# Will this change to a Trainium2 kernel pass its check?

The kernel runs 3 model parts in a row (dcn, ernie, nllbd) on the 8 cores of one Trainium2 chip. It is written with Tile and Bass and kept as a source tree under src/, which a build step joins into one file. The check builds it, runs it in the instruction-level simulator with the race detector on, and compares the outputs with a reference. The source before the change passes.

## The change

~~~diff
--- a/src/common/arena.py
+++ b/src/common/arena.py
@@ -15,7 +15,10 @@
                 assert name not in self.plan, name
                 self.plan[name] = entry
         self.check()
-        self.banks = {}
+        self.banks, self.now = {}, 0
+    def at(self, stage):
+        assert self.stage[stage] >= self.now, stage
+        self.now = self.stage[stage]
     def span(self, name):
         first, last, offset, shape, dtype = self.plan[name]
         return self.stage[first], self.stage[last], offset, offset + prod(shape[1:]) * SIZE[dtype]
@@ -28,6 +31,8 @@
                     break
                 assert a1 < b0 or b1 < a0, f"{name} and {other} share bytes from {low} in stages {max(a0, b0)}..{min(a1, b1)}"
     def __getitem__(self, name):
+        first, last = self.span(name)[:2]
+        assert first <= self.now <= last, f"{name} is used in stage {list(self.stage)[self.now]}"
         if name not in self.placed:
             _, _, offset, shape, dtype = self.plan[name]
             self.placed[name] = self.nc.alloc_sbuf_tensor_at(name, shape, dtype, offset=self.base + offset)
--- a/src/common/kernel.py
+++ b/src/common/kernel.py
@@ -12,6 +12,8 @@
         if chain not in self.line_sets:
             self.line_sets[chain] = {e: self.line(f"{chain}_{e}") for e in ENGINES}
         return Section(self, name, self.line_sets[chain], reads)
+    def at(self, stage):
+        self.arena.at(stage)
     def bank(self, i):
         return self.arena.bank(i)
     def __getitem__(self, name):
--- a/src/dcn/layers.py
+++ b/src/dcn/layers.py
@@ -53,6 +53,7 @@
     piece(3)
     norm.post(f, "R")
 def run(k, stream):
+    k.at("dcn")
     with k.section("dcn") as s:
         f = Flow(k, s)
         begin(f, stream)
--- a/src/dcn/output.py
+++ b/src/dcn/output.py
@@ -18,8 +18,10 @@
         for name in ("yB", "yE"):
             mark = added(k, s, name, banks)
         s.done(mark, k["tmp"], k["bias_sum"], *(k.bank(b) for b in banks))
-def interleave(t):
-    return t.rearrange("t (h p c) -> t h c p", p=128, c=4)
+def in_order(t):
+    return t.rearrange("t (h c p) -> t h p c", c=4, p=128)
+def by_feature(t):
+    return t.rearrange("t (h p c) -> t h p c", p=128, c=4)
 def rows_of_e(k, bank):
     nc, y = k.nc, k["yE"]
     with k.section("rows E", reads=["ident"]) as s:
@@ -28,7 +30,7 @@
             t = nc.tensor.transpose(out[:64, c * 128 : c * 128 + 128], y[:, c, :], k["ident"][:, :])
         turned = s.PE.mark(t)
         s.wait(k.act, turned)
-        copied = s.ACT.mark(nc.scalar.copy(interleave(k["rowsE"][:, :]), out[:64, :512].rearrange("t (h c p) -> t h c p", h=1, c=4)))
+        copied = s.ACT.mark(nc.scalar.copy(by_feature(k["rowsE"][:, :]), in_order(out[:64, :512])))
         s.done(turned, y)
         s.done(copied, bank, k["rowsE"])
 def store_e(k, root):
@@ -45,7 +47,7 @@
                 t = nc.tensor.transpose(out[:n, at : at + 128], y[:, 2 * pair + h, c * n : c * n + n], k["ident"][:, :])
         turned = s.PE.mark(t)
         s.wait(k.act, turned)
-        copied = s.ACT.mark(nc.scalar.copy(interleave(rows[:n, :]), out[:n, :].rearrange("t (h c p) -> t h c p", h=2, c=4)))
+        copied = s.ACT.mark(nc.scalar.copy(by_feature(rows[:n, :]), in_order(out[:n, :])))
         s.done(turned, y)
         s.done(copied, bank, rows)
     first = 256 + wave.first + n * pair
--- a/src/dcn/plan.py
+++ b/src/dcn/plan.py
@@ -12,18 +12,18 @@
             *each(both("x0", "h1a", "h1b"), STATE),
             *each(both("h2a", "h2b"), HALF),
             *each(both("statA"), [128, 2, 64], F32),
-            *each(both("statR"), [128, 2, 192], F32),
+            *each(both("statR"), [128, 2, 192], F32, "a_attn"),
             *each(["xb1", "xb2", "xb3", "xo1", "xo2", "sq"], STATE),
-            *each(["xf0", "xf1", "tmp"], STATE, F32),
-            *each(["rstd0"], [128, 256], F32),
-            *each(["bias_sum", "half_g"], [128, 4], F32),
+            *each(["xf0", "xf1", "tmp"], STATE, F32, "a_attn"),
+            *each(["rstd0"], [128, 256], F32, "a_attn"),
+            *each(["bias_sum", "half_g"], [128, 4], F32, "a_attn"),
         ),
         (150 * KB, *each(["xrows0", "xrows1"], [128, 1024])),
         (
             ROWS,
-            *each(["yE", "yA"], [128, 4, 64], last="a_qkv"),
-            *each(["yB"], [128, 4, 128], last="a_qkv"),
-            ("rowsE", "a_qkv", "a_attn", [64, 512], BF),
+            *each(["yE", "yA"], [128, 4, 64], last="a_o"),
+            *each(["yB"], [128, 4, 128], last="a_attn"),
+            ("rowsE", "a_o", "a_o", [64, 512], BF),
         ),
     )
 
--- a/src/ernie/plan.py
+++ b/src/ernie/plan.py
@@ -4,22 +4,22 @@
     return blocks(
         (
             W,
-            ("w_q", "dcn", "a_attn", [128, 8, 256], BF),
-            ("w_k", "dcn", "a_attn", [128, 8, 128], BF),
-            ("w_v", "dcn", "a_attn", [128, 8, 128], BF),
-            ("w_o", "dcn", "n_self", [128, 2, 1024], BF),
-            ("w_gate", "dcn", "n_cross", [128, 8, 384], BF),
-            ("w_up", "dcn", "n_cross", [128, 8, 384], BF),
-            ("w_down", "dcn", "n_mlp", [128, 3, 1024], BF),
+            ("w_q", "dcn", "a_mlp", [128, 8, 256], BF),
+            ("w_k", "dcn", "a_mlp", [128, 8, 128], BF),
+            ("w_v", "dcn", "a_mlp", [128, 8, 128], BF),
+            ("w_o", "a_qkv", "n_mlp", [128, 2, 1024], BF),
+            ("w_gate", "a_qkv", "b_mlp", [128, 8, 384], BF),
+            ("w_up", "a_qkv", "b_mlp", [128, 8, 384], BF),
+            ("w_down", "a_qkv", "b_down", [128, 3, 1024], BF),
         ),
         (
             KEEP,
             ("tab", "dcn", "a_o", [128, 2, 768], BF),
-            ("y_allA", "start", "n_cross", [128, 8, 256], BF),
-            ("y_allB", "dcn", "end", [128, 8, 512], BF),
+            ("y_allA", "start", "b_mlp", [128, 8, 256], BF),
+            ("y_allB", "a_attn", "b_down", [128, 8, 512], BF),
         ),
         (A_WORK, ("turn_rows", "start", "dcn", [128, 2, 6, 64], BF), ("turn_dup", "start", "dcn", [128, 2, 6, 64, 2], BF)),
-        (198 * KB, *((f"rows0_{i}", "a_o", "end", [128, 1024], BF) for i in range(2))),
+        (198 * KB, *((f"rows0_{i}", "b_o", "end", [128, 1024], BF) for i in range(2))),
         (
             0,
             ("root1B", "end", "end", [64, 8, 1024], BF),
@@ -30,84 +30,84 @@
     return blocks(
         (
             at(0),
-            ("kA", "a_qkv", "n_self", [128, 256], BF),
-            ("vA", "a_qkv", "n_self", [128, 2, 128], BF),
+            ("kA", "a_qkv", "n_cross", [128, 256], BF),
+            ("vA", "a_qkv", "n_cross", [128, 2, 128], BF),
             ("qA", "a_qkv", "a_attn", [128, 2, 256], BF),
             ("x0A", "a_qkv", "a_o", [128, 8, 32], BF),
             ("x1A", "a_o", "a_down", [128, 8, 32], F32),
-            ("partsA", "a_qkv", "a_down", [128, 8, 256], BF),
-            ("h2_allA", "a_attn", "a_mlp", [128, 8, 256], BF),
+            ("partsA", "a_attn", "a_down", [128, 8, 256], BF),
+            ("h2_allA", "a_o", "a_mlp", [128, 8, 256], BF),
         ),
         (
             at(12),
             ("sq_yA", "a_qkv", "a_qkv", [128, 8, 256], BF),
             ("rstdA", "a_qkv", "a_qkv", [128, 256], F32),
-            ("csA", "a_qkv", "a_qkv", [128, 2, 256], F32),
+            ("csA", "a_qkv", "a_qkv", [128, 2, 256], BF),
             ("rawA", "a_qkv", "a_qkv", [128, 3, 256], BF),
             ("vTA", "a_qkv", "a_qkv", [128, 256], BF),
-            ("prodA", "a_qkv", "a_qkv", [128, 6, 256], F32),
+            ("prodA", "a_qkv", "a_qkv", [128, 6, 256], BF),
         ),
         (
             at(12),
             ("pA", "a_attn", "a_attn", [128, 768], BF),
             ("pTA", "a_attn", "a_attn", [128, 768], BF),
             ("statA", "a_attn", "a_attn", [128, 2, 4], F32),
-            ("mixA", "a_attn", "a_o", [128, 2, 256], BF),
+            ("mixA", "a_attn", "a_attn", [128, 2, 256], BF),
         ),
         (
             at(17),
-            ("shareA", "a_o", "a_down", [128, 8, 8, 32], BF),
+            ("shareA", "a_attn", "a_mlp", [128, 8, 8, 32], BF),
             ("sqA", "a_o", "a_o", [128, 8, 32], BF),
             ("rA", "a_o", "a_o", [128, 32], F32),
-            ("h2A", "a_o", "a_mlp", [128, 8, 32], BF),
+            ("h2A", "a_o", "a_o", [128, 8, 32], BF),
             *((f"{n}A{i}", "a_mlp", "a_mlp", [128, 256], F32) for n in ("th", "g") for i in range(2)),
-            ("hidA", "a_mlp", "a_down", [128, 3, 256], BF),
+            ("hidA", "a_mlp", "a_mlp", [128, 3, 256], BF),
         ),
         (
             at(30),
-            ("y1A", "a_down", "n_self", [128, 8, 32], BF),
-            ("odd", "a_down", "n_self", [128, 8, 16], BF),
-            ("rows1A", "a_down", "end", [32, 1024], BF),
+            ("y1A", "a_down", "b_o", [128, 8, 32], BF),
+            ("odd", "a_down", "a_down", [128, 8, 16], BF),
+            ("rows1A", "a_down", "b_o", [32, 1024], BF),
         ),
     )
 def wave_b():
     at = lambda kb: B_WORK + int(kb * KB)
     return blocks(
-        (at(0), ("sq_yB", "a_attn", "a_attn", [128, 8, 512], BF)),
-        (at(0), ("shareB", "n_self", "end", [128, 8, 8, 64], BF)),
+        (at(0), ("sq_yB", "a_o", "a_o", [128, 8, 512], BF)),
+        (at(0), ("shareB", "n_mlp", "b_down", [128, 8, 8, 64], BF)),
         (
             at(8),
-            ("rstdB", "a_attn", "a_o", [128, 512], F32),
-            ("csB", "a_attn", "a_o", [128, 2, 512], F32),
-            *((f"rawB{i}", "a_attn", "a_o", [128, 512], BF) for i in range(3)),
-            ("prodB", "a_attn", "a_o", [128, 2, 512], F32),
+            ("rstdB", "a_o", "a_mlp", [128, 512], F32),
+            ("csB", "a_o", "a_mlp", [128, 2, 512], BF),
+            *((f"rawB{i}", "a_o", "a_mlp", [128, 512], BF) for i in range(3)),
+            ("prodB", "a_o", "a_mlp", [128, 2, 512], BF),
         ),
-        (at(8), ("partsB", "a_mlp", "end", [128, 8, 512], BF)),
+        (at(8), ("partsB", "n_mlp", "end", [128, 8, 512], BF)),
         (
             at(21),
-            ("qB", "a_attn", "n_self", [128, 2, 512], BF),
-            ("kB", "a_attn", "n_self", [128, 512], BF),
-            ("vTB", "a_attn", "a_o", [128, 512], BF),
-            ("vB", "a_attn", "n_self", [128, 4, 128], BF),
-            ("x0B", "a_attn", "n_cross", [128, 8, 64], BF),
-            *((f"{n}B{i}", "a_o", "n_self", [128, 768], BF) for n in ("p", "pT") for i in range(2)),
-            *((f"statB{i}", "a_o", "n_self", [128, 2], F32) for i in range(2)),
-            ("mixB", "a_o", "n_self", [128, 2, 512], BF),
+            ("qB", "a_o", "n_cross", [128, 2, 512], BF),
+            ("kB", "a_o", "n_cross", [128, 512], BF),
+            ("vTB", "a_o", "a_mlp", [128, 512], BF),
+            ("vB", "a_mlp", "n_cross", [128, 4, 128], BF),
+            ("x0B", "a_o", "b_o", [128, 8, 64], BF),
+            *((f"{n}B{i}", "a_down", "n_cross", [128, 768], BF) for n in ("p", "pT") for i in range(2)),
+            *((f"statB{i}", "a_down", "n_cross", [128, 2], F32) for i in range(2)),
+            ("mixB", "a_down", "n_mlp", [128, 2, 512], BF),
         ),
         (
             at(36),
-            ("h2_allB", "n_self", "n_mlp", [128, 8, 512], BF),
-            ("x1B", "n_self", "end", [128, 8, 64], F32),
-            ("sqB", "n_self", "n_cross", [128, 8, 64], BF),
-            ("rB", "n_self", "n_cross", [128, 64], F32),
+            ("h2_allB", "b_o", "b_mlp", [128, 8, 512], BF),
+            ("x1B", "b_o", "end", [128, 8, 64], F32),
+            ("sqB", "b_o", "b_o", [128, 8, 64], BF),
+            ("rB", "b_o", "b_o", [128, 64], F32),
         ),
         (
             at(21),
-            ("h2B", "n_cross", "n_cross", [128, 8, 64], BF),
+            ("h2B", "b_o", "b_o", [128, 8, 64], BF),
         ),
-        (at(27), *((f"{n}B{i}", "n_cross", "n_mlp", [128, 512], F32) for n in ("th", "g") for i in range(2))),
-        (at(22), ("hidB", "n_cross", "end", [128, 3, 512], BF)),
-        (at(16), ("y1B", "n_mlp", "end", [128, 8, 64], BF), ("rows1B", "n_mlp", "end", [64, 1024], BF)),
+        (at(27), *((f"{n}B{i}", "b_mlp", "b_mlp", [128, 512], F32) for n in ("th", "g") for i in range(2))),
+        (at(22), ("hidB", "b_mlp", "b_down", [128, 3, 512], BF)),
+        (at(16), ("y1B", "end", "end", [128, 8, 64], BF), ("rows1B", "end", "end", [64, 1024], BF)),
     )
 def plan():
     return weights() | wave_a() | wave_b()
--- a/src/ernie/tokens.py
+++ b/src/ernie/tokens.py
@@ -1,6 +1,7 @@
 from concourse import mybir
 from src.common import norm
 from src.common.arena import BF
+from src.dcn.output import by_feature, in_order
 ADD, MUL = mybir.AluOpType.add, mybir.AluOpType.mult
 F = mybir.ActivationFunctionType
 def sum_parts(k, w, s, bank):
@@ -46,8 +47,7 @@
             t = nc.tensor.transpose(turned[:n, c * 128 : c * 128 + 128], y1[:, c, :], k["ident"][:, :])
         ready = s.PE.mark(t)
         s.wait(k.act, ready)
-        view = lambda ap, order: ap.rearrange(order, h=2, c=4)
-        copied = s.ACT.mark(nc.scalar.copy(view(out[:, :], "t (h p c) -> t h c p"), view(turned[:n, :], "t (h c p) -> t h c p")))
+        copied = s.ACT.mark(nc.scalar.copy(by_feature(out[:, :]), in_order(turned[:n, :])))
         s.done(ready, y1)
         s.done(copied, bank, out)
 
--- a/src/nllbd/mlp.py
+++ b/src/nllbd/mlp.py
@@ -66,7 +66,7 @@
         s.done(copied, total, turned, y2T, rows)
 def order(k):
     with k.section("y2 order") as s:
-        out = k["y2out"][:, :].rearrange("t (h p c) -> t h c p", h=2, c=4)
-        source = k["root2"][:, :, :].rearrange("t (h c) p -> t h c p", h=2)
+        out = k["y2out"][:, :].rearrange("t (h p c) -> t h p c", h=2, c=4)
+        source = k["root2"][:, :, :].rearrange("t (h c) p -> t h p c", h=2)
         s.done(s.DVE.mark(k.nc.vector.tensor_copy(out, source)), k["y2out"], k["root2"])
 
--- a/src/nllbd/plan.py
+++ b/src/nllbd/plan.py
@@ -13,15 +13,15 @@
         ),
         (
             190 * KB,
-            ("mem_rows", "a_qkv", "a_o", [128, 3, 1024], BF),
+            ("mem_rows", "a_qkv", "n_self", [128, 3, 1024], BF),
         ),
-        (64 * KB, ("memT", "a_o", "n_self", [128, 8, 384], BF)),
+        (64 * KB, ("memT", "n_self", "n_cross", [128, 8, 384], BF)),
         (
             196 * KB,
-            ("n_ck", "a_qkv", "n_cross", [128, 384], BF),
-            ("n_cv", "a_qkv", "n_cross", [128, 3, 128], BF),
-            ("n_bias", "a_qkv", "n_mlp", [128, 8], F32),
-            ("n_q", "a_qkv", "n_cross", [128, 2, 96], BF),
+            ("n_ck", "n_cross", "n_cross", [128, 384], BF),
+            ("n_cv", "n_cross", "n_cross", [128, 3, 128], BF),
+            ("n_bias", "a_down", "n_mlp", [128, 8], F32),
+            ("n_q", "a_down", "n_cross", [128, 2, 96], BF),
         ),
         (
             155 * KB,
@@ -35,8 +35,8 @@
         ),
         (
             60 * KB,
-            ("x3_all", "a_down", "n_self", [128, 8, 128], BF),
-            ("n_mix_all", "n_self", "n_cross", [128, 8, 96], BF),
+            ("x3_all", "a_down", "n_mlp", [128, 8, 128], BF),
+            ("n_mix_all", "a_down", "n_cross", [128, 8, 96], BF),
         ),
         (
             167 * KB + 512,
@@ -50,7 +50,7 @@
         ),
         (
             144 * KB,
-            ("n_parts", "n_cross", "n_mlp", STATE, BF),
+            ("n_parts", "n_mlp", "n_mlp", STATE, BF),
             ("n_hid", "n_mlp", "n_mlp", [128, 4, 96], BF),
             ("n_part", "n_mlp", "n_mlp", STATE, BF),
             ("y2T", "n_mlp", "n_mlp", [128, 96], BF),
--- a/src/schedule.py
+++ b/src/schedule.py
@@ -14,7 +14,7 @@
 from src.nllbd import plan as nllbd_plan
 from src.nllbd import weights as nllbd_weights
 from src.nllbd.config import OWN, SHARED, V
-STAGES = ["start", "dcn", "a_qkv", "a_attn", "a_o", "a_mlp", "a_down", "n_self", "n_cross", "n_mlp", "end"]
+STAGES = "start dcn a_qkv a_attn a_o a_mlp a_down n_self n_cross n_mlp b_o b_mlp b_down end".split()
 TOTAL = 207 * 1024
 TABLES = "natural_log_exp_and_others"
 NLLB_CHUNKS = {"n_c": ("cq", "ck", "cv"), "n_qkv": ("q", "k", "v")}
@@ -34,36 +34,37 @@
     memory.fetch(k, k.sp)
     stream.issue("nllbd", chunks("n_c", "n_qkv", "n_o", "n_co", "n_up", "n_down"), 1)
 def between(k, stream, sums):
+    k.at("a_qkv")
     weights.fold(k, ["w_k", "w_v"], "ernie_g_a")
     own_tokens(k, stream.rank, A)
     stream_on(k, stream)
     project.scales(k, A, k.bank(3))
     output.join_rest(k, sums)
     project.wave_a(k, A)
+    project.values(k, A, k.bank(0))
+    k.at("a_attn")
+    attend_a.weights(k, A)
     with exchange.gather(k, k["y_allB"][:, :, :], "b") as send:
         output.add_rest(k, (4, 5))
         send(flat(k["yB"]))
-    root = k.nc.dram_tensor("root0", [8, 64, 512], BF)
-    with exchange.to_root(k, [root[:, :, :]], "r0") as send:
+def ernie(k, stream, beside):
+    with exchange.swap(k, k["partsA"][:, :, :], "a1") as send:
+        attend_a.mix(k, A)
+        share.all_of(k, A, "mix W_o A", "w_o", k["mixA"], (0, 1, 2, 3))
+        send(heads(k["shareA"]))
+    k.at("a_o")
+    root0 = k.nc.dram_tensor("root0", [8, 64, 512], BF)
+    with exchange.to_root(k, [root0[:, :, :]], "r0") as send:
         output.rows_of_e(k, k.bank(4))
         send([k["rowsE"][:, :]])
-    return root
-def ernie(k, stream, beside):
-    project.values(k, A, k.bank(0))
-    with exchange.swap(k, k["partsA"][:, :, :], "a1") as send:
-        attend_a.weights(k, A)
-        beside("scales p0")
-        attend_a.mix(k, A)
-        beside("p1")
-        share.all_of(k, A, "mix W_o A", "w_o", k["mixA"], (0, 1, 2, 3))
-        send(heads(k["shareA"]))
-    beside("p2 p3 turns fg v m1")
+    beside("p0 scales p1")
     with exchange.gather(k, k["h2_allA"][:, :, :], "a0") as send:
         tokens.out_residual(k, A, k.bank(0))
-        beside("s0")
+        beside("p2")
         tokens.out_norm(k, A, k.bank(1))
         send(flat(k["h2A"]))
-    beside("s1 s2 rA0")
+    k.at("a_mlp")
+    beside("fg p3 turns")
     with exchange.swap(k, k["partsA"][:, :, :], "a1") as send:
         for m in range(3):
             both = k.bank(m % 2)
@@ -72,71 +73,79 @@
         k.act.preload_act_table_set(TABLES)
         share.all_of(k, A, "hid W_down A", "w_down", k["hidA"], (0, 1, 0, 1))
         send(heads(k["shareA"]))
-    beside("s3 s4 s5 s6")
+    k.at("a_down")
+    beside("s0 s1 s2")
     with exchange.gather(k, k["x3_all"][:, :, :], "a0") as send:
         tokens.down_residual(k, A, k.bank(0))
         send(flat(k["odd"]))
-    beside("s7 s8 s9 o0 o1 o2 o3 o4 send_o")
-    root = k.nc.dram_tensor("root1A", [8, 32, 1024], BF)
-    with exchange.to_root(k, [root[:, :, :]], "r1a") as send:
-        tokens.rows(k, A, k.bank(1))
-        send([k["rows1A"][:, :]])
-    return root
-def nllbd(k, beside, root0, root1):
+    beside("v fq s3 s4")
+    return root0
+def nllbd(k, beside, root0):
     mixed, b_v = k["n_mix_all"][:, :, :], k["n_bias"][:, V : V + 1]
-    beside("fq")
+    k.at("n_self")
     state.start(k)
     state.centred(k, "xn0", 0, gathered=True)
     attend.own(k, (0, 1, 3))
     state.add_bias(k, "xn0", "nllbd_b_o")
     with exchange.gather(k, mixed, "a1") as send:
-        attend.attend(k, "self", k["n_k"], [k["n_v"][:, :]], 96, b_v, (0, 1), True, lambda: beside("x1"))
+        attend.attend(k, "self", k["n_k"], [k["n_v"][:, :]], 96, b_v, (0, 1), True, lambda: None)
         send(k["n_mix"][:, :])
-    beside("h2 send_h2 m2 fc rA1 rA2")
+    beside("s5 s6 m1")
     state.project(k, "xn0", "xn1", "n_o", (0, 1))
     state.centred(k, "xn1", 0)
+    k.at("n_cross")
+    beside("m2 fc")
     attend.cross_query(k, (3, 1))
     state.add_bias(k, "xn1", "nllbd_b_co")
     values = [k["n_cv"][:, i, :] for i in range(3)]
     with exchange.gather(k, mixed, "a0") as send:
-        attend.attend(k, "cross", k["n_ck"], values, 384, k.column["nllbd_b_cv"], (0, 1), False, lambda: beside("g0"))
+        attend.attend(k, "cross", k["n_ck"], values, 384, k.column["nllbd_b_cv"], (0, 1), False, lambda: None)
         send(k["n_mix"][:, :])
-    beside("u0 g1 a0 u1 g2 a1 u2")
-    for _ in exchange.on_root(k):
-        output.store_e(k, root0)
-        k.sp.dma_start(k.outs[1][0:256, :].rearrange("(r t) f -> r t f", r=8), root1[:, :, :])
+    beside("s7 s8 s9 fu")
     state.project(k, "xn1", "xn0", "n_co", (0, 1))
-    beside("a2 fu")
+    k.at("n_mlp")
     state.centred(k, "xn0", 0)
     with exchange.swap(k, k["n_parts"][:, :, :], "a1") as send:
         nllbd_mlp.up(k, (0, 3, 1))
         state.add_bias(k, "xn0", "nllbd_b_down")
         nllbd_mlp.share(k, "xn0", (0, 1))
         send(k["n_part"][:, :, :])
-    beside("d0 d1 d2 d3 d4 send_d")
+    beside("o0 o1 o2 o3 o4 send_o")
     root = k["root2"][:, :, :]
     with exchange.gather(k, root, "a0") as send:
         nllbd_mlp.finish(k, (0, 1))
         send(k["y2rows"][:, :])
-    beside("rA3 rB0 rB1")
     nllbd_mlp.order(k)
     k.sp.dma_start(k.outs[2][:, :], k["y2out"][:, :])
+    k.at("b_o")
+    beside("rA0 rA1 rA2 x1 h2 send_h2")
+    root1 = k.nc.dram_tensor("root1A", [8, 32, 1024], BF)
+    with exchange.to_root(k, [root1[:, :, :]], "r1a") as send:
+        tokens.rows(k, A, k.bank(1))
+        send([k["rows1A"][:, :]])
+    k.at("b_mlp")
+    beside("rA3 rB0 g0 u0 g1 a0 u1 g2 a1 u2 a2")
+    k.at("b_down")
+    beside("d0 d1 d2 d3 d4 send_d rB1 rB2 rB3")
+    k.at("end")
+    for _ in exchange.on_root(k):
+        output.store_e(k, root0)
+        k.sp.dma_start(k.outs[1][0:256, :].rearrange("(r t) f -> r t f", r=8), root1[:, :, :])
     beside("y1")
 def vectors(k):
     with k.section("turn v1", "side", ["ident"]) as s:
-        columns.turn(k, s, "v1", k.bank(3))
-        columns.turn(k, s, "v2", k.bank(2))
+        s.wait(k.pe, columns.turn(k, s, "v1", k.bank(3)))
+        columns.turn(k, s, "v2", k.bank(3))
     attend.clear(k)
 def other_pieces(k):
     folds = {"fc": "n_c", "fq": "n_qkv", "fu": "n_up"}
     pieces = {piece: lambda name=name: nllbd_weights.fold(k, name, k.bank(3)) for piece, name in folds.items()}
     pieces["fg"] = lambda: weights.fold(k, ["w_gate", "w_up"], "ernie_g_m")
     return pieces | {"v": lambda: vectors(k), "m1": lambda: memory.turn(k, (4, 5)), "m2": lambda: memory.project(k, (6, 7))}
-def finish(k, beside):
+def finish(k):
     root = k["root1B"][:, :, :]
     with exchange.to_root(k, [root], "r1b", lambda dst, r: dst[:, r, :]) as send:
         send([k["rows1B"][:, :]])
-    beside("rB2 rB3")
     for _ in exchange.on_root(k):
         k.sp.dma_start(k.outs[1][256:768, :].rearrange("(r t) f -> t r f", r=8), root)
 def run(tc, ins, outs):
@@ -147,14 +156,13 @@
         with exchange.gather(k, k["y_allA"][:, :, :], "a0") as send:
             sums = layers.run(k, stream)
             send(flat(k["yA"]))
-        root0 = between(k, stream, sums)
+        between(k, stream, sums)
         pieces = wave_b.pieces(k, stream.rank) | other_pieces(k)
         def beside(names):
             for name in names.split():
                 pieces.pop(name.replace("_", " "))()
-        root1 = ernie(k, stream, beside)
-        nllbd(k, beside, root0, root1)
-        finish(k, beside)
+        nllbd(k, beside, ernie(k, stream, beside))
+        finish(k)
         assert not pieces, pieces
     k.arena.close()
 
~~~

## Review

The change reorders the schedule in src/schedule.py, moves lifetimes in three plans, narrows csA, prodA, csB and prodB to BF, and adds a stage assertion in the arena. What is the old order of pieces and sections in lines 1 to 80 of src/schedule.py?

~~~text
$ cat -n src/schedule.py | sed -n '1,80p'
1	from src.common import columns, consts, exchange
2	from src.common.arena import BF, Arena
3	from src.common.kernel import Kernel
4	from src.common.stream import Stream
5	from src.common.views import flat, heads, own_tokens
6	from src.dcn import layers, load, output
7	from src.dcn import plan as dcn_plan
8	from src.dcn.config import COLUMNS
9	from src.ernie import attend_a, mlp, project, share, tables, tokens, wave_b, weights
10	from src.ernie import plan as ernie_plan
11	from src.ernie.config import A
12	from src.nllbd import attend, memory, state
13	from src.nllbd import mlp as nllbd_mlp
14	from src.nllbd import plan as nllbd_plan
15	from src.nllbd import weights as nllbd_weights
16	from src.nllbd.config import OWN, SHARED, V
17	STAGES = ["start", "dcn", "a_qkv", "a_attn", "a_o", "a_mlp", "a_down", "n_self", "n_cross", "n_mlp", "end"]
18	TOTAL = 207 * 1024
19	TABLES = "natural_log_exp_and_others"
20	NLLB_CHUNKS = {"n_c": ("cq", "ck", "cv"), "n_qkv": ("q", "k", "v")}
21	def open_kernel(tc, ins, outs):
22	    constants, end = consts.plan(203 * 1024, 158 * 1024, "start", "end")
23	    tables = []
24	    for name, wide, rows_at, turned in (("v0", 4, 162, "dcn"), ("v1", 4, 140, "a_down"), ("v2", 1, 141, "a_down")):
25	        table, end = columns.plan(end, name, wide, rows_at * 1024, turned)
26	        tables.append(table)
27	    return Kernel(tc, ins, outs, Arena(tc, [dcn_plan.plan(), ernie_plan.plan(), nllbd_plan.plan(), constants, *tables], STAGES, TOTAL))
28	def stream_on(k, stream):
29	    chunks = lambda *names: [nllbd_weights.loads(k, name, NLLB_CHUNKS.get(name)) for name in names]
30	    stream.issue("ernie", weights.others(k), 2)
31	    with k.section("fetch v1") as s:
32	        columns.fetch(k, s, "v1", SHARED, k.sp)
33	        columns.fetch(k, s, "v2", OWN, k.sp)
34	    memory.fetch(k, k.sp)
35	    stream.issue("nllbd", chunks("n_c", "n_qkv", "n_o", "n_co", "n_up", "n_down"), 1)
36	def between(k, stream, sums):
37	    weights.fold(k, ["w_k", "w_v"], "ernie_g_a")
38	    own_tokens(k, stream.rank, A)
39	    stream_on(k, stream)
40	    project.scales(k, A, k.bank(3))
41	    output.join_rest(k, sums)
42	    project.wave_a(k, A)
43	    with exchange.gather(k, k["y_allB"][:, :, :], "b") as send:
44	        output.add_rest(k, (4, 5))
45	        send(flat(k["yB"]))
46	    root = k.nc.dram_tensor("root0", [8, 64, 512], BF)
47	    with exchange.to_root(k, [root[:, :, :]], "r0") as send:
48	        output.rows_of_e(k, k.bank(4))
49	        send([k["rowsE"][:, :]])
50	    return root
51	def ernie(k, stream, beside):
52	    project.values(k, A, k.bank(0))
53	    with exchange.swap(k, k["partsA"][:, :, :], "a1") as send:
54	        attend_a.weights(k, A)
55	        beside("scales p0")
56	        attend_a.mix(k, A)
57	        beside("p1")
58	        share.all_of(k, A, "mix W_o A", "w_o", k["mixA"], (0, 1, 2, 3))
59	        send(heads(k["shareA"]))
60	    beside("p2 p3 turns fg v m1")
61	    with exchange.gather(k, k["h2_allA"][:, :, :], "a0") as send:
62	        tokens.out_residual(k, A, k.bank(0))
63	        beside("s0")
64	        tokens.out_norm(k, A, k.bank(1))
65	        send(flat(k["h2A"]))
66	    beside("s1 s2 rA0")
67	    with exchange.swap(k, k["partsA"][:, :, :], "a1") as send:
68	        for m in range(3):
69	            both = k.bank(m % 2)
70	            mlp.products(k, A, m, both[:, :256], both[:, 256:])
71	            mlp.activate(k, A, m, both[:, :256], both[:, 256:])
72	        k.act.preload_act_table_set(TABLES)
73	        share.all_of(k, A, "hid W_down A", "w_down", k["hidA"], (0, 1, 0, 1))
74	        send(heads(k["shareA"]))
75	    beside("s3 s4 s5 s6")
76	    with exchange.gather(k, k["x3_all"][:, :, :], "a0") as send:
77	        tokens.down_residual(k, A, k.bank(0))
78	        send(flat(k["odd"]))
79	    beside("s7 s8 s9 o0 o1 o2 o3 o4 send_o")
80	    root = k.nc.dram_tensor("root1A", [8, 32, 1024], BF)
~~~

How does src/common/arena.py place tiles, check overlaps and treat the stage order?

~~~text
$ cat -n src/common/arena.py | sed -n '1,80p'
1	from math import prod
2	from concourse import mybir
3	BF, F32 = mybir.dt.bfloat16, mybir.dt.float32
4	KB = 1024
5	SIZE = {BF: 2, F32: 4}
6	class Arena:
7	    def __init__(self, tc, plans, stages, total):
8	        self.nc, self.stage = tc.nc, {s: i for i, s in enumerate(stages)}
9	        self.base = -(-self.nc.sbuf_base // 32) * 32
10	        self.guard = self.nc.sbuf_tensor("arena", [128, total], mybir.dt.uint8)
11	        self.guard.__enter__()
12	        self.plan, self.placed, self.total = {}, {}, total
13	        for plan in plans:
14	            for name, entry in plan.items():
15	                assert name not in self.plan, name
16	                self.plan[name] = entry
17	        self.check()
18	        self.banks = {}
19	    def span(self, name):
20	        first, last, offset, shape, dtype = self.plan[name]
21	        return self.stage[first], self.stage[last], offset, offset + prod(shape[1:]) * SIZE[dtype]
22	    def check(self):
23	        spans = sorted(((self.span(n), n) for n in self.plan), key=lambda x: x[0][2])
24	        for i, ((a0, a1, lo, hi), name) in enumerate(spans):
25	            assert lo % 32 == 0 and hi <= self.total, (name, lo, hi)
26	            for (b0, b1, low, _), other in spans[i + 1 :]:
27	                if low >= hi:
28	                    break
29	                assert a1 < b0 or b1 < a0, f"{name} and {other} share bytes from {low} in stages {max(a0, b0)}..{min(a1, b1)}"
30	    def __getitem__(self, name):
31	        if name not in self.placed:
32	            _, _, offset, shape, dtype = self.plan[name]
33	            self.placed[name] = self.nc.alloc_sbuf_tensor_at(name, shape, dtype, offset=self.base + offset)
34	        return self.placed[name]
35	    def pair(self, i):
36	        if not self.banks:
37	            for name in (0, 1, 2, 3, 4, 6):
38	                self.banks[name] = self.nc.alloc_psum_tensor(f"bank{name}", [128, 512 if name < 4 else 1024], F32)
39	        return self.banks[i][:, :]
40	    def bank(self, i):
41	        at = 512 * (i % 2)
42	        return self.pair(i) if i < 4 else self.pair(i - i % 2)[:, at : at + 512]
43	    def close(self):
44	        self.guard.__exit__(None, None, None)
45	def follow(offset, *entries):
46	    plan = {}
47	    for name, first, last, shape, dtype in entries:
48	        plan[name] = (first, last, offset, shape, dtype)
49	        offset += -(-prod(shape[1:]) * SIZE[dtype] // 32) * 32
50	    return plan, offset
51	def blocks(*all_blocks):
52	    plan = {}
53	    for offset, *entries in all_blocks:
54	        plan |= follow(offset, *entries)[0]
55	    return plan
~~~

The arena checks overlaps by byte offsets and declared stages. Which banks and exchange names does each piece of wave B use?

~~~text
$ cat -n src/ernie/wave_b.py | sed -n '1,56p'
1	from src.common import exchange
2	from src.common.views import flat, heads, own_tokens
3	from src.dcn import output
4	from src.ernie import attend_b, mlp, project, share, tokens
5	from src.ernie.config import A, B
6	def projections(k, rank):
7	    def scales():
8	        own_tokens(k, rank, B)
9	        project.scales(k, B, k.bank(3))
10	    def chunk(c):
11	        if c < 4:
12	            project.chunk_product(k, B, c, k.bank(4 + c))
13	        if 0 < c < 4:
14	            project.chunk_swap(k, B, c - 1, k.bank(3 + c))
15	        if c > 1:
16	            project.chunk_turn(k, B, c - 2, k.bank(2 + c))
17	    def last():
18	        project.chunk_turn(k, B, 3, k.bank(7))
19	        chunk(4)
20	        project.values(k, B, k.bank(3))
21	    return {"scales": scales, "turns": last} | {f"p{c}": lambda c=c: chunk(c) for c in range(4)}
22	def attention(k):
23	    return {f"s{n}": lambda n=n: attend_b.piece(k, B, n) for n in range(attend_b.PIECES)}
24	def shared(k, prefix, name, weight, act):
25	    banks = lambda i: (4, 5) if i % 2 == 0 else (6, 7)
26	    def product(i):
27	        if i < 4:
28	            share.products(k, B, name, weight, k[act], (2 * i, 2 * i + 1), banks(i))
29	        if i:
30	            share.evacuate(k, B, (2 * i - 2, 2 * i - 1), banks(i - 1))
31	    def send():
32	        with exchange.swap(k, k["partsB"][:, :, :], "b") as send:
33	            send(heads(k["shareB"]))
34	    return {f"{prefix}{i}": lambda i=i: product(i) for i in range(5)} | {f"send {prefix}": send}
35	def residual(k):
36	    def send():
37	        with exchange.gather(k, k["h2_allB"][:, :, :], "b") as send:
38	            send(flat(k["h2B"]))
39	    return {"x1": lambda: tokens.out_residual(k, B, k.bank(2)), "h2": lambda: tokens.out_norm(k, B, k.bank(2)), "send h2": send}
40	def feed_forward(k):
41	    banks = lambda m: (k.bank(4), k.bank(5)) if m % 2 == 0 else (k.bank(6), k.bank(7))
42	    pieces = {}
43	    for m in range(3):
44	        pieces[f"g{m}"] = lambda m=m: mlp.products(k, B, m, banks(m)[0], None)
45	        pieces[f"u{m}"] = lambda m=m: mlp.products(k, B, m, None, banks(m)[1])
46	        pieces[f"a{m}"] = lambda m=m: mlp.activate(k, B, m, *banks(m))
47	    return pieces
48	def rows_of_y0(k):
49	    one = lambda wave, pair: lambda: output.rows_of(k, wave, pair, k.bank(3), pair % 2, "side")
50	    return {f"r{wave.name}{pair}": one(wave, pair) for wave in (A, B) for pair in range(4)}
51	def last(k):
52	    tokens.down_residual(k, B, k.bank(2))
53	    tokens.rows(k, B, k.bank(2))
54	def pieces(k, rank):
55	    out = projections(k, rank) | attention(k) | shared(k, "o", "mix W_o B", "w_o", "mixB") | residual(k)
56	    return out | rows_of_y0(k) | feed_forward(k) | shared(k, "d", "hid W_down B", "w_down", "hidB") | {"y1": lambda: last(k)}
~~~

Which base offsets and tiles does src/ernie/plan.py give?

~~~text
$ cat -n src/ernie/plan.py | sed -n '1,60p'
1	from src.common.arena import BF, F32, KB, blocks
2	W, B_WORK, A_WORK, KEEP = 64 * KB, 94 * KB, 142 * KB, 175 * KB
3	def weights():
4	    return blocks(
5	        (
6	            W,
7	            ("w_q", "dcn", "a_attn", [128, 8, 256], BF),
8	            ("w_k", "dcn", "a_attn", [128, 8, 128], BF),
9	            ("w_v", "dcn", "a_attn", [128, 8, 128], BF),
10	            ("w_o", "dcn", "n_self", [128, 2, 1024], BF),
11	            ("w_gate", "dcn", "n_cross", [128, 8, 384], BF),
12	            ("w_up", "dcn", "n_cross", [128, 8, 384], BF),
13	            ("w_down", "dcn", "n_mlp", [128, 3, 1024], BF),
14	        ),
15	        (
16	            KEEP,
17	            ("tab", "dcn", "a_o", [128, 2, 768], BF),
18	            ("y_allA", "start", "n_cross", [128, 8, 256], BF),
19	            ("y_allB", "dcn", "end", [128, 8, 512], BF),
20	        ),
21	        (A_WORK, ("turn_rows", "start", "dcn", [128, 2, 6, 64], BF), ("turn_dup", "start", "dcn", [128, 2, 6, 64, 2], BF)),
22	        (198 * KB, *((f"rows0_{i}", "a_o", "end", [128, 1024], BF) for i in range(2))),
23	        (
24	            0,
25	            ("root1B", "end", "end", [64, 8, 1024], BF),
26	        ),
27	    )
28	def wave_a():
29	    at = lambda kb: A_WORK + int(kb * KB)
30	    return blocks(
31	        (
32	            at(0),
33	            ("kA", "a_qkv", "n_self", [128, 256], BF),
34	            ("vA", "a_qkv", "n_self", [128, 2, 128], BF),
35	            ("qA", "a_qkv", "a_attn", [128, 2, 256], BF),
36	            ("x0A", "a_qkv", "a_o", [128, 8, 32], BF),
37	            ("x1A", "a_o", "a_down", [128, 8, 32], F32),
38	            ("partsA", "a_qkv", "a_down", [128, 8, 256], BF),
39	            ("h2_allA", "a_attn", "a_mlp", [128, 8, 256], BF),
40	        ),
41	        (
42	            at(12),
43	            ("sq_yA", "a_qkv", "a_qkv", [128, 8, 256], BF),
44	            ("rstdA", "a_qkv", "a_qkv", [128, 256], F32),
45	            ("csA", "a_qkv", "a_qkv", [128, 2, 256], F32),
46	            ("rawA", "a_qkv", "a_qkv", [128, 3, 256], BF),
47	            ("vTA", "a_qkv", "a_qkv", [128, 256], BF),
48	            ("prodA", "a_qkv", "a_qkv", [128, 6, 256], F32),
49	        ),
50	        (
51	            at(12),
52	            ("pA", "a_attn", "a_attn", [128, 768], BF),
53	            ("pTA", "a_attn", "a_attn", [128, 768], BF),
54	            ("statA", "a_attn", "a_attn", [128, 2, 4], F32),
55	            ("mixA", "a_attn", "a_o", [128, 2, 256], BF),
56	        ),
57	        (
58	            at(17),
59	            ("shareA", "a_o", "a_down", [128, 8, 8, 32], BF),
60	            ("sqA", "a_o", "a_o", [128, 8, 32], BF),
~~~

Which offsets and lifetimes does src/dcn/plan.py give, since the change extends its tiles to a_attn and a_o?

~~~text
$ cat -n src/dcn/plan.py | sed -n '1,28p'
1	from src.common.arena import BF, F32, KB, blocks
2	WEIGHTS, WORK, ROWS = 0, 94 * KB, 198 * KB
3	STATE, HALF = [128, 4, 256], [128, 2, 256]
4	def plan():
5	    each = lambda names, shape, dtype=BF, last="dcn": [(name, "dcn", last, shape, dtype) for name in names]
6	    both = lambda *names: [f"{name}_{who}" for name in names for who in ("own", "oth")]
7	    weight = lambda n, *names: each([f"w_{name}" for name in names], [128, n, 512])
8	    return blocks(
9	        (WEIGHTS, *weight(8, "c0", "d1a", "c1", "c2", "d1b", "d3"), *weight(16, "d2")),
10	        (
11	            WORK,
12	            *each(both("x0", "h1a", "h1b"), STATE),
13	            *each(both("h2a", "h2b"), HALF),
14	            *each(both("statA"), [128, 2, 64], F32),
15	            *each(both("statR"), [128, 2, 192], F32),
16	            *each(["xb1", "xb2", "xb3", "xo1", "xo2", "sq"], STATE),
17	            *each(["xf0", "xf1", "tmp"], STATE, F32),
18	            *each(["rstd0"], [128, 256], F32),
19	            *each(["bias_sum", "half_g"], [128, 4], F32),
20	        ),
21	        (150 * KB, *each(["xrows0", "xrows1"], [128, 1024])),
22	        (
23	            ROWS,
24	            *each(["yE", "yA"], [128, 4, 64], last="a_qkv"),
25	            *each(["yB"], [128, 4, 128], last="a_qkv"),
26	            ("rowsE", "a_qkv", "a_attn", [64, 512], BF),
27	        ),
28	    )
~~~

How do rows_of, store_e, add_rest and join_rest use chains, banks and sp in src/dcn/output.py?

~~~text
$ cat -n src/dcn/output.py | sed -n '1,52p'
1	from concourse import mybir
2	from src.common.arena import BF
3	from src.dcn import norm
4	from src.dcn.config import PARTS
5	ADD = mybir.AluOpType.add
6	def added(k, s, name, banks):
7	    ts = PARTS[name]
8	    for c in range(4):
9	        source = k.bank(banks[c // 2])[:, c % 2 * 256 + ts.start : c % 2 * 256 + ts.stop]
10	        mark = s.DVE.mark(k.nc.vector.scalar_tensor_tensor(k[name][:, c, :], source, k["bias_sum"][:, c : c + 1], k["tmp"][:, c, ts], ADD, ADD))
11	    s.done(mark, k[name])
12	    return mark
13	def join_rest(k, arrived):
14	    with k.section("y0 rest", reads=["eps5"]) as s:
15	        s.done(norm.join(k, s, "R", arrived), *(k[n] for n in ("tmp", "half_g", "xf0", "xf1", "rstd0", "statR_own", "statR_oth")))
16	def add_rest(k, banks):
17	    with k.section("y0 B and E") as s:
18	        for name in ("yB", "yE"):
19	            mark = added(k, s, name, banks)
20	        s.done(mark, k["tmp"], k["bias_sum"], *(k.bank(b) for b in banks))
21	def interleave(t):
22	    return t.rearrange("t (h p c) -> t h c p", p=128, c=4)
23	def rows_of_e(k, bank):
24	    nc, y = k.nc, k["yE"]
25	    with k.section("rows E", reads=["ident"]) as s:
26	        out = bank.bitcast(BF)
27	        for c in range(4):
28	            t = nc.tensor.transpose(out[:64, c * 128 : c * 128 + 128], y[:, c, :], k["ident"][:, :])
29	        turned = s.PE.mark(t)
30	        s.wait(k.act, turned)
31	        copied = s.ACT.mark(nc.scalar.copy(interleave(k["rowsE"][:, :]), out[:64, :512].rearrange("t (h c p) -> t h c p", h=1, c=4)))
32	        s.done(turned, y)
33	        s.done(copied, bank, k["rowsE"])
34	def store_e(k, root):
35	    for half in range(2):
36	        rows = k.outs[0][0:256, 512 * half : 512 * half + 512]
37	        k.sp.dma_start(rows.rearrange("(q t) f -> q t f", q=4), root[half::2, :, :])
38	def rows_of(k, wave, pair, bank, slot, chain):
39	    nc, y, rows, n = k.nc, k["y_all" + wave.name], k[f"rows0_{slot}"], wave.pair
40	    with k.section(f"rows {wave.name}{pair}", chain, ["ident"]) as s:
41	        out = bank.bitcast(BF)
42	        for h in range(2):
43	            for c in range(4):
44	                at = (4 * h + c) * 128
45	                t = nc.tensor.transpose(out[:n, at : at + 128], y[:, 2 * pair + h, c * n : c * n + n], k["ident"][:, :])
46	        turned = s.PE.mark(t)
47	        s.wait(k.act, turned)
48	        copied = s.ACT.mark(nc.scalar.copy(interleave(rows[:n, :]), out[:n, :].rearrange("t (h c p) -> t h c p", h=2, c=4)))
49	        s.done(turned, y)
50	        s.done(copied, bank, rows)
51	    first = 256 + wave.first + n * pair
52	    k.sp.dma_start(k.outs[0][first : first + n, :], rows[:n, :])
~~~

The sums read by add_rest lie in banks 4 and 5, and attend_a.weights now runs before add_rest. Which banks does src/ernie/attend_a.py use?

~~~text
$ cat -n src/ernie/attend_a.py | sed -n '1,58p'
1	from src.common import softmax
2	from src.common.arena import BF
3	WIDTH, BASE = (128, 256), (0, 256)
4	def weights(k, w):
5	    nc, q, keys, p, stat = k.nc, k["qA"], k["kA"], k["pA"], k["statA"]
6	    top, total = stat[:, 0, :], stat[:, 1, :]
7	    with k.section("softmax A", w.chain, ["ident", "causal"]) as s:
8	        scored = []
9	        for i in range(2):
10	            bank, n = k.bank(i), WIDTH[i]
11	            for h in range(2):
12	                nc.tensor.matmul(bank[:, h * n : h * n + n], lhsT=q[:, h, i * 128 : i * 128 + 128], rhs=keys[:, :n], start=h == 0, stop=False)
13	                mm = nc.tensor.matmul(bank[:, h * n + n - 128 : h * n + n], lhsT=k["ident"][:, :], rhs=k["causal"][:, :], start=False, stop=h == 1)
14	            scored.append(s.PE.mark(mm))
15	        summed = []
16	        for i in range(2):
17	            n = WIDTH[i]
18	            s.wait(k.dve, scored[i])
19	            found = softmax.peak(k, s, k.bank(i)[:, : 2 * n].rearrange("p (h r) -> p h r", h=2), top[:, 2 * i : 2 * i + 2])
20	            s.wait(k.act, found)
21	            for h in range(2):
22	                at, row = BASE[i] + h * n, 2 * i + h
23	                mark = softmax.exps(k, s, k.bank(i)[:, h * n : h * n + n], p[:, at : at + n], top[:, row : row + 1], total[:, row : row + 1])
24	            summed.append(mark)
25	            s.done(mark, k.bank(i))
26	        for i in range(2):
27	            n = WIDTH[i]
28	            s.wait(k.dve, summed[i])
29	            inverse = softmax.inverse(k, s, total[:, 2 * i : 2 * i + 2])
30	            s.wait(k.dve, inverse)
31	            for h in range(2):
32	                at, row = BASE[i] + h * n, 2 * i + h
33	                weighed = softmax.weigh(k, s, p[:, at : at + n], total[:, row : row + 1])
34	        s.done(scored[1], q, keys)
35	        s.done(weighed, p, stat)
36	def mix(k, w):
37	    nc, v, p, pT, out = k.nc, k["vA"], k["pA"], k["pTA"], k["mixA"]
38	    with k.section("mix A", w.chain, ["ident"]) as s:
39	        turned = k.bank(2).bitcast(BF)
40	        for j in range(6):
41	            t = nc.tensor.transpose(turned[:, j * 128 : j * 128 + 128], p[:, j * 128 : j * 128 + 128], k["ident"][:, :])
42	        ready = s.PE.mark(t)
43	        s.wait(k.dve, ready)
44	        copied = s.DVE.mark(nc.vector.tensor_copy(pT[:, :], turned[:, :768]))
45	        s.wait(k.pe, copied)
46	        bank = k.bank(3)
47	        for h in range(2):
48	            nc.tensor.matmul(bank[:, h * 256 : h * 256 + 128], lhsT=v[:, 0, :], rhs=pT[:, h * 128 : h * 128 + 128], start=True, stop=True)
49	            for j in range(2):
50	                at = 256 + h * 256 + j * 128
51	                mm = nc.tensor.matmul(bank[:, h * 256 + 128 : h * 256 + 256], lhsT=v[:, j, :], rhs=pT[:, at : at + 128], start=j == 0, stop=j == 1)
52	        mixed = s.PE.mark(mm)
53	        s.wait(k.dve, mixed)
54	        sent = s.DVE.mark(nc.vector.tensor_copy(out[:, :, :].rearrange("p h t -> p (h t)"), bank))
55	        s.done(ready, p)
56	        s.done(copied, k.bank(2))
57	        s.done(mixed, v, pT)
58	        s.done(sent, out, bank)
~~~

attend_a.weights uses banks 0 and 1, mix A banks 2 and 3, so banks 4 and 5 keep their sums for add_rest. Which banks do the B attention pieces s0 to s9 use, and which bank is in flight between pieces?

~~~text
$ cat -n src/ernie/attend_b.py | sed -n '1,60p'
1	from src.common import softmax
2	from src.common.arena import BF
3	STEPS = [(h, i) for h in range(2) for i in range(2, 6)]
4	PIECES = len(STEPS) + 2
5	def scores(k, w, s, n):
6	    nc = k.nc
7	    h, i = STEPS[n]
8	    keys, bank = (i + 1) * 128, k.arena.pair(4 if n % 2 == 0 else 6)
9	    q, first = k["qB"][:, h, (i - 2) * 128 : (i - 1) * 128], min(keys, 512)
10	    nc.tensor.matmul(bank[:, :256], lhsT=q, rhs=k["kA"][:, :], start=True, stop=False)
11	    nc.tensor.matmul(bank[:, 256:first], lhsT=q, rhs=k["kB"][:, : first - 256], start=False, stop=keys > 512)
12	    if keys > 512:
13	        nc.tensor.matmul(bank[:, 512:keys], lhsT=q, rhs=k["kB"][:, 256 : keys - 256], start=True, stop=False)
14	    mark = s.PE.mark(nc.tensor.matmul(bank[:, keys - 128 : keys], lhsT=k["ident"][:, :], rhs=k["causal"][:, :], start=False, stop=True))
15	    s.done(mark, k["qB"], k["kA"], k["kB"])
16	    return bank, keys, mark
17	def mix(k, w, s, n):
18	    h, i = STEPS[n]
19	    for j in range(i + 1):
20	        value = k["vA"][:, j, :] if j < 2 else k["vB"][:, j - 2, :]
21	        mm = k.nc.tensor.matmul(k.bank(2)[:, (i - 2) * 128 : (i - 1) * 128], lhsT=value, rhs=k[f"pTB{n % 2}"][:, j * 128 : j * 128 + 128], start=j == 0, stop=j == i)
22	    mark = s.PE.mark(mm)
23	    s.done(mark, k[f"pTB{n % 2}"], k["vA"], k["vB"], k.bank(2))
24	    return h, i, mark
25	def piece(k, w, n):
26	    nc, reads = k.nc, ["ident"] + ["causal"] * (n < 8)
27	    with k.section(f"attend B{n}", w.chain, reads if n < 9 else []) as s:
28	        if n < 8:
29	            bank, keys, scored = scores(k, w, s, n)
30	        if 0 < n < 9:
31	            last = n - 1
32	            blocks, p, pT, total = STEPS[last][1] + 1, k[f"pB{last % 2}"], k[f"pTB{last % 2}"], k[f"statB{last % 2}"][:, 1:2]
33	            inverse = softmax.inverse(k, s, total)
34	            s.wait(k.dve, inverse)
35	            weighed = softmax.weigh(k, s, p[:, : blocks * 128], total)
36	            s.wait(k.pe, weighed)
37	            turned = k.bank(3).bitcast(BF)
38	            for j in range(blocks):
39	                t = nc.tensor.transpose(turned[:, j * 128 : j * 128 + 128], p[:, j * 128 : j * 128 + 128], k["ident"][:, :])
40	            ready = s.PE.mark(t)
41	            s.done(ready, p)
42	            s.done(weighed, k[f"statB{last % 2}"])
43	        if n > 1:
44	            h, i, mixed = mix(k, w, s, n - 2)
45	        if n < 8:
46	            p, stat = k[f"pB{n % 2}"], k[f"statB{n % 2}"]
47	            s.wait(k.dve, scored)
48	            found = softmax.peak(k, s, bank[:, :keys], stat[:, 0:1])
49	        if 0 < n < 9:
50	            engine, line, copy = (k.act, s.ACT, nc.scalar.copy) if n % 2 else (k.dve, s.DVE, nc.vector.tensor_copy)
51	            s.wait(engine, ready)
52	            copied = line.mark(copy(pT[:, : blocks * 128], turned[:, : blocks * 128]))
53	            s.done(copied, k.bank(3), pT)
54	        if n < 8:
55	            s.wait(k.act, found)
56	            summed = softmax.exps(k, s, bank[:, :keys], p[:, :keys], stat[:, 0:1], stat[:, 1:2])
57	            s.done(summed, bank, p, stat)
58	        if n > 1 and i == 5:
59	            s.wait(k.act, mixed)
60	            s.done(s.ACT.mark(nc.scalar.copy(k["mixB"][:, h, :], k.bank(2))), k["mixB"], k.bank(2))
~~~

Bank 2 is live from s2 to s5 and s6 to s9. Which bank does each function of src/nllbd/state.py use?

~~~text
$ cat -n src/nllbd/state.py | sed -n '1,49p'
1	from concourse import mybir
2	from src.common import norm
3	from src.common.layout import chunk_columns
4	from src.nllbd.config import EPS, N
5	ADD = mybir.AluOpType.add
6	def start(k):
7	    nc, x3 = k.nc, k["x3_all"]
8	    with k.section("x3") as s:
9	        source = x3[:, 0:6, :].rearrange("p r (c t) -> p c r t", c=8)
10	        out = k["xn0"][:, :, :].rearrange("p c (r t) -> p c r t", r=6)
11	        s.done(s.DVE.mark(nc.vector.tensor_copy(out, source)), k["xn0"], x3)
12	def centred(k, x, bank, gathered=False):
13	    x3 = k["x3_all"]
14	    act = (lambda c: x3[:, 0:6, c * 16 : c * 16 + 16]) if gathered else (lambda c: k["n_xb"][:, c, :])
15	    mean = k.bank(bank)[:, :N]
16	    with k.section("ln centre", reads=["mean1024"]) as s:
17	        ready, squared = norm.centre(k, s, k[x], act, k["n_cent"], k["n_sq"], mean)
18	        s.done(ready[1], k[x], mean, x3 if gathered else k["n_xb"], k["n_cent"])
19	        s.done(squared[1], k["n_sq"], k["n_cent"])
20	def scale(k, s, bank):
21	    var = k.bank(bank)[:, :N]
22	    summed = norm.mean(k, s, var, lambda c: k["n_sq"][:, c, :])
23	    ln, exp = norm.rsqrt(k, s, k["n_r"][:, :], var, EPS, summed)
24	    s.done(summed, k["n_sq"])
25	    s.done(ln, k.bank(bank))
26	    s.done(exp, k["n_r"])
27	    return exp
28	def add_bias(k, x, bias):
29	    nc, t, b = k.nc, k[x], k.column[bias]
30	    with k.section(f"add {bias}", reads=["v1_cols"]) as s:
31	        s.done(s.DVE.mark(nc.vector.tensor_tensor(t[:, :, :], t[:, :, :], b[:, :].unsqueeze(2).broadcast_to([128, 8, N]), ADD)), t)
32	def project(k, x, new, w, banks):
33	    nc, mix, old, out, xb = k.nc, k["n_mix_all"], k[x], k[new], k["n_xb"]
34	    with k.section(f"project {w}") as s:
35	        for half in range(2):
36	            bank = k.bank(banks[half])
37	            for j in range(4):
38	                c = 4 * half + j
39	                for kk in range(8):
40	                    mm = nc.tensor.matmul(bank[:, j * N : j * N + N], lhsT=k[w][:, kk, chunk_columns(c)], rhs=mix[:, kk, :], start=kk == 0, stop=kk == 7)
41	            ready = s.PE.mark(mm)
42	            cs = slice(4 * half, 4 * half + 4)
43	            s.wait(k.dve, ready)
44	            added = s.DVE.mark(nc.vector.tensor_tensor(out[:, cs, :], bank[:, : 4 * N].rearrange("p (c t) -> p c t", c=4), old[:, cs, :], ADD))
45	            s.wait(k.act, added)
46	            copied = s.ACT.mark(nc.scalar.copy(xb[:, cs, :], out[:, cs, :]))
47	            s.done(added, bank, out, old)
48	        s.done(ready, k[w], mix)
49	        s.done(copied, xb, out)
~~~

state.py leaves bank 2 to wave B. What does columns.turn return, and which last reader of the bank stands behind that mark, now that v2 reuses bank 3 after only a PE wait?

~~~text
$ cat -n src/common/columns.py | sed -n '1,31p'
1	from src.common.arena import BF, F32
2	def plan(offset, table, wide, rows_at, turned):
3	    n = 24
4	    tensors = {f"{table}_rows": ("start", turned, rows_at, [n, 128 * wide], BF)}
5	    tensors[f"{table}_cols"] = ("start", "end", offset, [128, n, wide], F32)
6	    tensors[f"{table}_bf"] = ("start", "end", offset + 96 * wide, [128, n, wide], BF)
7	    return tensors, offset + (96 + 64) * wide
8	def fetch(k, s, table, names, queue):
9	    rows, cols, exact, at = k[f"{table}_rows"], k[f"{table}_cols"], k[f"{table}_bf"], 0
10	    width = rows.shape[1]
11	    line = k.line(f"fetch_{table}")
12	    for name in names:
13	        n = k.ins[name].shape[0] // width
14	        mark = line.mark(queue.dma_start(rows[at : at + n, :], k.ins[name].rearrange("(k p) -> k p", p=width)), 16)
15	        k.column[name], k.column_bf[name] = (t[:, at : at + n, :].rearrange("p n c -> p (n c)") for t in (cols, exact))
16	        at += n
17	    k.rows[table] = at
18	    s.done(mark, rows)
19	    return mark
20	def turn(k, s, table, bank):
21	    nc, rows, cols, exact, n = k.nc, k[f"{table}_rows"], k[f"{table}_cols"], k[f"{table}_bf"], k.rows[table]
22	    wide = cols.shape[2]
23	    turned = bank.bitcast(BF)[:, : wide * 32].rearrange("p (c n) -> p n c", c=wide)[:, :n, :]
24	    for c in range(wide):
25	        ready = s.PE.mark(nc.tensor.transpose(turned[:, :, c], rows[:n, c::wide], k["ident"][:n, :n]))
26	    s.wait(k.dve, ready)
27	    nc.vector.tensor_copy(cols[:, :n, :], turned)
28	    copied = s.DVE.mark(nc.vector.tensor_copy(exact[:, :n, :], turned))
29	    s.done(ready, rows)
30	    s.done(copied, cols, exact, bank)
31	    return copied
~~~

turn returns the copy mark, so the PE wait covers bank 3. Does chunk_product for wave B read rstdB or csB, since p0 now stands before scales?

~~~text
$ cat -n src/ernie/project.py | sed -n '80,116p'
80	        s.done(q_done, q, prod, raw, rstd)
81	def chunk_product(k, w, chunk, bank):
82	    with k.section(f"project B{chunk}", w.chain) as s:
83	        s.done(s.PE.mark(project(k, w, chunk, bank)), k[("w_q", "w_q", "w_k", "w_v")[chunk]], k["y_all" + w.name], bank)
84	def chunk_swap(k, w, chunk, bank):
85	    nc, raw = k.nc, k[f"raw{w.name}{chunk}"]
86	    with k.section(f"swap B{chunk}", w.chain, ["turn"]) as s:
87	        copied = s.ACT.mark(nc.scalar.mul(raw[:, :], bank, SCALE if chunk < 2 else 1.0))
88	        s.wait(k.pe, copied)
89	        swapped = s.PE.mark(nc.tensor.matmul(bank, lhsT=k["turn"][:, :], rhs=raw[:, :], start=True, stop=True))
90	        s.done(copied, raw)
91	        s.done(swapped, raw, bank)
92	def chunk_turn(k, w, chunk, bank):
93	    nc, cs, prod = k.nc, k["cs" + w.name], k["prod" + w.name]
94	    with k.section(f"turn B{chunk}", w.chain) as s:
95	        if chunk == 3:
96	            s.done(s.DVE.mark(nc.vector.tensor_tensor(k["vTB"][:, :], bank, k["rstdB"][:, :], MUL)), bank, k["vTB"], k["rstdB"])
97	            return
98	        raw, out = k[f"raw{w.name}{chunk}"], k["kB"][:, :] if chunk == 2 else k["qB"][:, chunk, :]
99	        crossed = s.DVE.mark(nc.vector.tensor_tensor(prod[:, 1, :], bank, cs[:, 1, :], MUL))
100	        straight = s.DVE.mark(nc.vector.tensor_tensor(prod[:, 0, :], raw[:, :], cs[:, 0, :], MUL))
101	        s.wait(k.dve, straight)
102	        done = s.DVE.mark(nc.vector.tensor_tensor(out, prod[:, 0, :], prod[:, 1, :], ADD))
103	        s.done(crossed, bank)
104	        s.done(straight, raw, cs)
105	        s.done(done, out.tensor, prod)
106	def values(k, w, bank):
107	    nc, vT, v, n = k.nc, k["vT" + w.name], k["v" + w.name], w.tokens // 128
108	    with k.section(f"values {w.name}", w.chain, ["ident"]) as s:
109	        out = bank.bitcast(BF)
110	        for j in range(n):
111	            t = nc.tensor.transpose(out[:, j * 128 : j * 128 + 128], vT[:, j * 128 : j * 128 + 128], k["ident"][:, :])
112	        turned = s.PE.mark(t)
113	        s.wait(k.act, turned)
114	        copied = s.ACT.mark(nc.scalar.copy(v[:, :, :].rearrange("p j e -> p (j e)"), out[:, : n * 128]))
115	        s.done(turned, vT)
116	        s.done(copied, v, bank)
~~~

chunk_product reads no rstdB. Which columns, bank and tiles does fold use in src/nllbd/weights.py, now that fq, fc and fu run at other places?

~~~text
$ cat -n src/nllbd/weights.py | sed -n '1,39p'
1	from concourse import mybir
2	from src.common.layout import mapped_rows, plain_rows
3	from src.nllbd.config import CQ, K, Q, UP, V
4	ADD, MUL = mybir.AluOpType.add, mybir.AluOpType.mult
5	def loads(k, first, names=None):
6	    t = k[first]
7	    if names:
8	        return t, [(t[:, i, chunks, :], source) for i, n in enumerate(names) for chunks, source in mapped_rows(k.ins["nllbd_w_" + n])]
9	    w = k.ins["nllbd_w_" + first.removeprefix("n_")]
10	    if first == "n_up":
11	        return t, [(t[:, chunks, :], source) for chunks, source in mapped_rows(w)]
12	    chunks = w.shape[0] // 128
13	    return t, [(t[:, j : j + 2, :], plain_rows(w[j * 128 : j * 128 + 256, :])) for j in range(0, chunks, 2)]
14	FOLDS = {
15	    "n_qkv": ("a", [(Q, "b_q", 0), (K, "b_k", 1), (V, "b_v", 2)], 3),
16	    "n_c": ("c", [(CQ, "b_cq", 0)], 1),
17	    "n_up": ("m", [(UP + j, "b_up", j) for j in range(4)], 4),
18	}
19	def columns_of(k, name, kk, i):
20	    return k[name][:, kk, 128 * i : 128 * i + 128] if name == "n_up" else k[name][:, i, kk, :]
21	def fold(k, name, bank):
22	    nc, w, out = k.nc, k[name], k["n_bias"]
23	    norm, columns, width = FOLDS[name]
24	    with k.section(f"fold {name}", "side", ["v1_cols", "v1_bf", "v2_cols"]) as s:
25	        for i, (_, _, at) in enumerate(columns):
26	            for kk in range(8):
27	                b = k.column_bf["nllbd_b_" + norm][:, kk : kk + 1]
28	                mm = nc.tensor.matmul(bank[:, i : i + 1], lhsT=columns_of(k, name, kk, at), rhs=b, start=kk == 0, stop=kk == 7)
29	        ready = s.PE.mark(mm)
30	        s.wait(k.dve, ready)
31	        for i, (column, bias, _) in enumerate(columns):
32	            j = column - UP if bias == "b_up" else 0
33	            added = s.DVE.mark(nc.vector.tensor_tensor(out[:, column : column + 1], bank[:, i : i + 1], k.column["nllbd_" + bias][:, j : j + 1], ADD))
34	        for kk in range(8):
35	            g = k.column["nllbd_g_" + norm][:, kk : kk + 1]
36	            part = w[:, kk, :] if name == "n_up" else w[:, :width, kk, :]
37	            scaled = s.DVE.mark(nc.vector.tensor_scalar(part, part, g, None, MUL))
38	        s.done(added, bank, out)
39	        s.done(scaled, w)
~~~

The stages of the tiles in src/common/consts.py were not shown; this point and src/ernie/share.py, mlp.py and weights.py stay open. On the lines that were read no hazard fires. Does the check of the changed kernel agree?

## Verdict

1. The change delays wave B, moves NLLB ahead of its end, retypes cs and prod to BF, and makes Arena refuse a tile used outside its stages.
2. PSUM: bank 2 holds the B mix over s2 to s5 and s6 to s9 (attend_b.py 21, 58-60). v now falls between s2 and s3; its v2 turn moved to bank 3, behind a PE wait on the copy mark (columns.py 28-31). The NLLB sections between s6 and s7 leave bank 2 alone.
3. Banks 4 and 5 hold the sums for add_rest; attend_a.weights uses 0 and 1, so they survive. tmp and bias_sum end near 139 KB, below A_WORK at 142 KB, and now last to a_attn.
4. Order: p0 needs no scales (project.py 81-83); v precedes fq, m2 precedes fc, fu precedes up, send_o precedes x1.
5. Stages: n_mix_all and n_bias are fetched before at("n_self") and start at a_down; memT (64-70 KB) starts after w_q and w_k end at a_mlp; y_allA and y_allB cover rA3 and rB3.
6. Open: the stages in consts.py, the bodies of share.py, ernie/mlp.py and ernie/weights.py, and BF rounding against the tolerance, which is likely small. Weighed together, the kernel likely passes.

Forecast: passes.

## The check

~~~text
tile_stack_dcn_ernie_nllbd.py: 41 modules, 1950 lines
Relative error of output 0 in the simulator: 2.633e-03
Relative error of output 1 in the simulator: 4.375e-03
Relative error of output 2 in the simulator: 5.528e-03
1 passed
~~~

## What the pass rests on

The check passed, with relative errors of 2.6e-3 to 5.5e-3, so the BF rounding and the stages hold. The PE wait between the two column turns guards bank 3, which both now share. Which line of src/ carries that wait, and how often?

~~~text
$ grep -rnE 'columns\.turn\(' src
src/schedule.py:137:        s.wait(k.pe, columns.turn(k, s, "v1", k.bank(3)))
src/schedule.py:138:        columns.turn(k, s, "v2", k.bank(3))
src/dcn/layers.py:22:    turned = columns.turn(k, s, "v0", f.claim(0))
~~~

The search showed the wait once, at src/schedule.py line 137, with the v2 turn on the same bank at line 138. Does the race detector report bank 3 when PE no longer waits for the v1 copy?

The wait at src/schedule.py line 137 holds PE until the second DVE copy of the v1 columns has read bank 3. Both turns share one section, and the wait inside columns.turn (columns.py line 26) makes DVE wait for PE, not PE for DVE. Without line 137 the v2 transpose can write the first columns of bank 3 while DVE still reads the v1 columns there, which nothing orders. Before the change v2 used bank 2, so no such wait was needed.

~~~diff
--- a/src/schedule.py
+++ b/src/schedule.py
@@ -134,7 +134,7 @@
     beside("y1")
 def vectors(k):
     with k.section("turn v1", "side", ["ident"]) as s:
-        s.wait(k.pe, columns.turn(k, s, "v1", k.bank(3)))
+        columns.turn(k, s, "v1", k.bank(3))
         columns.turn(k, s, "v2", k.bank(3))
     attend.clear(k)
 def other_pieces(k):
~~~

Data race: the race detector should stop the run with a RaceCondition on bank 3, between the PE transpose of v2 and a DVE copy of v1 in the section "turn v1".

~~~text
tile_stack_dcn_ernie_nllbd.py: 41 modules, 1950 lines
E   concourse.bass_interp.WorkerRaceCondition: Worker process crashed during simulation: 1 (exit code 1), 2 (exit code 1), 3 (exit code 1), 4 (exit code 1), 5 (exit code 1), 6 (exit code 1), 7 (exit code 1)
E   Worker 1 raised bass_rust.PsumBankConflict: PSUM bank conflict (core 0): DVE READ(bank3) and the earlier PE WRITE(bank3) both use PSUM bank 3, partitions 0-31, and nothing orders them: the earlier instruction is PE instruction #556 and engine DVE is only synchronized with PE instructions through #555. Two engines may not access one 2048-byte PSUM bank within the same 32-partition quadrant at the same time, reads included and whether or not their bytes overlap (here partitions 0-127 on PE and 0-127 on DVE): the bank is one single-ported RAM per partition and the hardware does not arbitrate. On trn2 the NEFF runs to completion and NRT reports TRAINIUM_NC_ERROR_TYPE_PSUM_COLLISION (NRT_EXEC_COMPLETED_WITH_ERR, code 1004), a colliding read can return corrupted data and a colliding Activation or DVE write is mostly dropped; measured for every pairing of a PE write, an Activation read or write and a DVE read or write in one block, clean across quadrants and across banks. Order the two with a semaphore wait, or put them on different banks. (neuron-cc's scheduler fences such pairs, in a 
E   Prior Instruction I-3978 :  PE Matmult wait:S[fetch_v2]>=112 out=[dt.bfloat16@bank3_set:[[1024, 128], [1, 10]]] in=[dt.bfloat16@timed_kernel/ident_203_set:[[128, 10], [1, 10]], dt.bfloat16@timed_kernel/v2_rows_3027_set:[[128, 10], [1, 128]]] start_tensor_calc=True stop_tensor_calc=True is_transpose=True tile_size=(32, 128) tile_position=(0, 0)  update:S[side_pe]++1 layer=timed_kernel
E   Current Instruction I-3976 : DVE TensorCopy wait:S[side_dve]>=52 out=[dt.float32@timed_kernel/v1_cols_3016_set:[[96, 128], [1, 72]]] in=[dt.bfloat16@bank3_set:[[1024, 128], [1, 18], [32, 4]]]  layer=timed_kernel
E   Prior WRITE AP: PhysicalAccessPattern(ap=[[1024, 128], [1, 10]], offset=0, dtype=dt.bfloat16, dynamic_ap_info=None, memref='bank3', memsetref='bank3_set', shape_register=None, bass_ap=None)
E   Current READ AP: PhysicalAccessPattern(ap=[[1024, 128], [1, 18], [32, 4]], offset=0, dtype=dt.bfloat16, dynamic_ap_info=None, memref='bank3', memsetref='bank3_set', shape_register=None, bass_ap=None)
E   Prior Instruction Traceback:
E     File "test_sim_stack_dcn_ernie_nllbd.py", line 1161, in test_tile_stack_dcn_ernie_nllbd
E       _rtest()
E     File "test_sim_stack_dcn_ernie_nllbd.py", line 867, in test_tile_stack_dcn_ernie_nllbd
E       _ret = tile_stack_dcn_ernie_nllbd_kernel(tc, ins, outs)
E     File "src/main.py:9, in tile_stack_dcn_ernie_nllbd_kernel
E       schedule__run(tc, ins, outs)
E     File "src/schedule.py:164, in schedule__run
E       schedule__nllbd(k, beside, schedule__ernie(k, stream, beside))
E     File "src/schedule.py:81, in schedule__ernie
E       beside("v fq s3 s4")
E     File "src/schedule.py:163, in beside
E       pieces.pop(name.replace("_", " "))()
E     File "src/schedule.py:144, in <lambda>
E       return pieces | {"v": lambda: schedule__vectors(k), "m1": lambda: nllbd_memory__turn(k, (4, 5)), "m2": lambda: nllbd_memory__project(k, (6, 7))}
E     File "src/schedule.py:138, in schedule__vectors
E       common_columns__turn(k, s, "v2", k.bank(3))
E     File "src/common/columns.py:25, in common_columns__turn
E       ready = s.PE.mark(nc.tensor.transpose(turned[:, :, c], rows[:n, c::wide], k["ident"][:n, :n]))
E   Current Instruction Traceback:
E     File "test_sim_stack_dcn_ernie_nllbd.py", line 1161, in test_tile_stack_dcn_ernie_nllbd
E       _rtest()
E     File "test_sim_stack_dcn_ernie_nllbd.py", line 867, in test_tile_stack_dcn_ernie_nllbd
E       _ret = tile_stack_dcn_ernie_nllbd_kernel(tc, ins, outs)
E     File "src/main.py:9, in tile_stack_dcn_ernie_nllbd_kernel
E       schedule__run(tc, ins, outs)
E     File "src/schedule.py:164, in schedule__run
E       schedule__nllbd(k, beside, schedule__ernie(k, stream, beside))
E     File "src/schedule.py:81, in schedule__ernie
E       beside("v fq s3 s4")
E     File "src/schedule.py:163, in beside
E       pieces.pop(name.replace("_", " "))()
E     File "src/schedule.py:144, in <lambda>
E       return pieces | {"v": lambda: schedule__vectors(k), "m1": lambda: nllbd_memory__turn(k, (4, 5)), "m2": lambda: nllbd_memory__project(k, (6, 7))}
...
E       common_columns__turn(k, s, "v1", k.bank(3))
E     File "src/common/columns.py:27, in common_columns__turn
E       nc.vector.tensor_copy(cols[:, :n, :], turned)
E   (The other workers' errors are in this exception's `raised`, and on stderr.)
1 failed
~~~

## Why

In src/schedule.py the changed kernel turns both v1 and v2 through bank 3, and line 137 makes PE wait for the mark that columns.turn returns, the second DVE copy of v1. With that wait the kernel passed. Without it, worker 1 raised PsumBankConflict: the v2 transpose (src/common/columns.py line 25) and the DVE copy into v1_cols (line 27) met unordered on bank 3. The runs isolate this wait alone; the other reorderings, the new stages and the BF tiles passed together and were not tested one by one.

The two turns in the section "turn v1" held on separate banks (3 and 2) in the source before the change without a wait of PE between them, held on one bank with it, and failed on one bank without it.

Read before the verdict: src/schedule.py:1-80, src/common/arena.py:1-80, src/ernie/wave_b.py:1-56, src/ernie/plan.py:1-60, src/dcn/plan.py:1-28, src/dcn/output.py:1-52, src/ernie/attend_a.py:1-58, src/ernie/attend_b.py:1-60, src/nllbd/state.py:1-49, src/common/columns.py:1-31, src/ernie/project.py:80-116, src/nllbd/weights.py:1-39.
